# Will this change to a Trainium2 kernel pass its check?

The kernel runs 3 model parts in a row (beit, qwen317, starcoder3) on the 8 cores of one Trainium2 chip. It is written with Tile and Bass and kept as a source tree under src/, which a build step joins into one file. The check builds it, runs it in the instruction-level simulator with the race detector on, and compares the outputs with a reference. The source before the change passes.

## The change

~~~diff
--- a/src/common/sems.py
+++ b/src/common/sems.py
@@ -1,6 +1,6 @@
 from types import SimpleNamespace
 LOADS = 10
-EXCHANGES = 35
+EXCHANGES = 32
 def take(tc):
     one = tc.alloc_semaphore
     many = lambda name, n: [one(f"{name}{i}") for i in range(n)]
--- a/src/order/front.py
+++ b/src/order/front.py
@@ -30,7 +30,7 @@
         (5, "p"): finish(7, (4,), 16),
     }
     at, ends = b_attn.run(k, at, (3, 4, 0, 1, 2), {3: (0, (3,)), 4: (1, (4,)), 1: (2, (0, 1))}, between, turned[-1])
-    b_attn.send(k, 33, (2,), ends[2])
+    b_attn.send(k, 30, (2,), ends[2])
     return at
 def handover(k, at):
     nc, s, t = k.nc, k.s, k.t
@@ -63,7 +63,7 @@
     at = b_mlp.turn(k, at, 1, four)
     at, step = b_mlp.enter_finish(k, at, (0, 1), 32, step)
     b_mlp.gather(k, 4, (0, 1), step)
-    at = b_mlp.enter_sum(k, at, (33,), (2,), 0)
+    at = b_mlp.enter_sum(k, at, (30,), (2,), 0)
     step = at.dve
     at = b_mlp.down(k, at, 4, 1, turned4, 1)
     b_mlp.send(k, 6, (4,), (at.w - 1,))
@@ -74,7 +74,7 @@
     warm(k, at.n, 4)
     at = q_tok.arrive(k, at, 0, 8, 16)
     at, step = b_mlp.enter_finish(k, at, (2,), 0, step)
-    b_mlp.gather(k, 34, (2,), step)
+    b_mlp.gather(k, 31, (2,), step)
     b_mlp.table(k)
     zero = at.n
     at = b_mlp.up(k, at, 0, 4)
--- a/src/order/qwen.py
+++ b/src/order/qwen.py
@@ -19,7 +19,9 @@
     at = q_qkv.turn(k, at, 0)
     at = b_mlp.down(k, at, 0, 2, turned0, 2, (1,))
     at = q_attn.score(k, at, 0, n)
+    n = at.n
     at = q_qkv.product(k, at, 1, 9)
+    stream.issue(k, star.loads(k, 0, (s.pn, n + 1)), 6)
     n = at.n
     at = q_attn.turn(k, at, 0, u)
     turned1 = at.n
@@ -38,26 +40,27 @@
     at = q_attn.score(k, at, 1, n)
     b_mlp.table(k)
     two = at.n
-    at = b_mlp.up(k, at, 2, 34)
+    at = b_mlp.up(k, at, 2, 31)
     b_mlp.activate(k, 4, two, turned0)
     norm.table(k)
+    at = q_tok.enter_sum(k, at, 0, 10)
     n = at.n
     at = q_attn.turn(k, at, 1, u + 2)
     turned2 = at.n
     at = b_mlp.turn(k, at, 4, two)
+    at = q_tok.enter_finish(k, at, 0, 13)
     at = q_attn.mix(k, at, 1, n)
     n = at.n - 1
-    at = q_tok.enter_sum(k, at, 0, 10)
-    at = q_attn.project(k, at, 1, n, 11, lambda at: q_tok.enter_finish(k, at, 0, 13))
+    at = q_attn.project(k, at, 1, n, 11)
     done = (s.pw, 2 * at.w)
-    at = b_mlp.down(k, at, 2, 4, turned2, 33)
+    at = b_mlp.down(k, at, 2, 4, turned2, 30)
     return at, done, at.w - 1
 def mlp(k, at, attention_done, beit_down):
     nc, s = k.nc, k.s
     nc.sync.wait_ge(*attention_done)
     stream.issue(k, qwen.loads(k, 4, ((s.got[13], 16), None)), 6)
-    stream.issue(k, star.loads(k, 0, (s.sent[14], 16)), 6)
-    stream.issue(k, star.loads(k, 1, (s.sent[15], 16)), 6)
+    stream.issue(k, star.loads(k, 1, (s.sent[14], 16)), 6)
+    stream.issue(k, star.loads(k, 2, (s.sent[15], 16)), 6)
     step, turned = [at], []
     def turn(m, made):
         def stage():
@@ -80,9 +83,9 @@
     w = at.w
     for h in range(2):
         q_mlp.block(k, w, w, 1, 0, h, 14)
-    stream.issue(k, star.loads(k, 2, (s.pw, 2 * w + 2)), 6)
-    stream.issue(k, star.loads(k, 3, (s.sent[17], 16)), 6)
-    stream.issue(k, star.loads(k, 4, (s.pw, 2 * w + 4)), 6)
+    stream.issue(k, star.loads(k, 3, (s.pw, 2 * w + 2)), 6)
+    stream.issue(k, star.loads(k, 4, (s.sent[17], 16)), 6)
+    stream.issue(k, star.loads(k, 5, (s.pw, 2 * w + 4)), 6)
     norm.table(k)
     n = at.n
     step[0] = s_tok.arrive_sum(k, q_tok.leave(k, at, 0, 15), 0, n)
--- a/src/order/star.py
+++ b/src/order/star.py
@@ -20,9 +20,6 @@
             step[0] = more(s_mlp.turn(k, step[0], m, made, 1))
             nc.tensor.wait_ge(s.fn[n % 4], n // 4 + 1)
         return stage
-    def arrive(at):
-        n = at.n
-        return s_tok.arrive_sum(k, q_tok.leave(k, at, 1, 16), 1, n)
     w = at.w
     s_mlp.block(k, w, 0, 0, 17)
     s_mlp.block(k, w, 0, 1, 17, turn(0, w))
@@ -31,15 +28,13 @@
         for x in (15, 16):
             eng.wait_ge(s.sent[x], 16)
     nc.gpsimd.wait_ge(s.credit[1], 16)
-    y1_done = (s.fn[(step[0].n + 1) % 4], (step[0].n + 1) // 4 + 1)
-    at = s_mlp.down(k, step[0]._replace(w=w + 1), 0, 0, turned[0], 21, between=rest(0, w, arrive))
-    at = step[0]._replace(w=at.w)
-    at = s_mlp.down(k, at, 0, 1, turned[0], 22, (0,))
-    at = s_tok.arrive_center(k, at, 1)
-    at = s_mlp.down(k, at, 0, 1, turned[0], 22, (1,))
-    at = s_mlp.down(k, at, 0, 2, turned[0], 23, (0,))
-    at = s_tok.arrive_finish(k, at, 1, 18)
-    at = s_mlp.down(k, at, 0, 2, turned[0], 23, (1,))
+    n = step[0].n
+    y1_done = (s.fn[n % 4], n // 4 + 1)
+    step[0] = s_tok.arrive_sum(k, q_tok.leave(k, step[0], 1, 16), 1, n)
+    at = s_mlp.down(k, step[0]._replace(w=w + 1), 0, 0, turned[0], 21, between=rest(0, w, lambda at: s_tok.arrive_center(k, at, 1)))
+    at = s_tok.arrive_finish(k, step[0]._replace(w=at.w), 1, 18)
+    for i in (1, 2):
+        at = s_mlp.down(k, at, 0, i, turned[0], 21 + i)
     at = b_mlp.leave(k, at, (12,), REST, 0)
     at = rows(k, at, t.qy[:], t.qrows[:32, :2048], y1_done, (by_act, by_dve))
     n = at.n - 2
@@ -48,21 +43,25 @@
     nc.scalar.copy(t.qrows[:32, 2048:], t.qrows[:32, :1024]).then_inc(s.res2, 1)
     for n in range(at.n - 3, at.n):
         nc.gpsimd.wait_ge(s.fn[n % 4], n // 4 + 1)
-    first.send(k, [((), 19, first.rows_of(k.y[0]), t.brows[:]), ((), 20, first.rows_of(k.y[1]), t.qrows[:32, :2048])])
+    landed(k, nc.tensor, "sbias")
+    nc.tensor.wait_ge(s.res2, 1)
+    gates = []
+    for i in (0, 1):
+        at, gate = s_tok.leave(k, at, 0, i, 21 + i)
+        gates.append(gate)
+    first.send(k, [((), 19, first.rows_of(k.y[0]), t.brows[:]), ((), 20, first.rows_of(k.y[1]), t.qrows[:32, :2048]), s_tok.piece(k, 0, gates)])
     w = at.w
     step[0] = at
     s_mlp.block(k, w, 1, 0, 18)
     s_mlp.block(k, w, 1, 1, 18, turn(1, w))
-    landed(k, nc.tensor, "sbias")
-    nc.tensor.wait_ge(s.res2, 1)
     at = s_mlp.down(k, step[0]._replace(w=w + 1), 1, 0, turned[1], 24, between=rest(1, w))
     at = step[0]._replace(w=at.w)
     for i in (1, 2):
         at = s_mlp.down(k, at, 1, i, turned[1], 24 + i)
-    pieces = []
-    for m in range(2):
-        for i in range(3):
-            at, piece = s_tok.leave(k, at, m, i, 21 + 3 * m + i, 27 + 3 * m + i)
-            pieces.append(piece)
-    first.send(k, pieces)
+    gates = []
+    for m, i in ((0, 2), (1, 0), (1, 1), (1, 2)):
+        at, gate = s_tok.leave(k, at, m, i, 21 + 3 * m + i)
+        gates.append(gate)
+    nc.gpsimd.wait_ge(s.sent[26], 16)
+    first.send(k, [s_tok.piece(k, 1, gates[:3]), s_tok.piece(k, 2, gates[3:])])
 
--- a/src/order/start.py
+++ b/src/order/start.py
@@ -23,6 +23,6 @@
     stream.issue(k, qwen.loads(k, 0))
     stream.issue(k, beit.mlp_loads(k))
     stream.issue(k, qwen.loads(k, 1, (None, (s.sent[0], 16))), 4)
-    stream.issue(k, qwen.loads(k, 2, ((s.got[33], 16),)), 5)
+    stream.issue(k, qwen.loads(k, 2, ((s.got[30], 16),)), 5)
     stream.issue(k, qwen.loads(k, 3, ((s.got[9], 16), (s.sent[10], 16))), 6)
 
--- a/src/schedule.py
+++ b/src/schedule.py
@@ -15,7 +15,7 @@
         done = {(k.s.end, 4): [v[:] for n, v in vars(t).items() if n[:4] != "sout" and n not in star_plan.UNDER_OUT] + [psum[:, :]]}
         done |= {(k.s.got[24], 16): [getattr(t, n)[:] for n in star_plan.UNDER_OUT]}
         done |= {(k.s.got[19 + i], first.LANDED): [k.y[i][:, :]] for i in range(2)}
-        done |= {(k.s.got[27 + i], first.LANDED): [getattr(t, f"sout{i}")[:]] for i in range(6)}
+        done |= {(k.s.got[27 + i], first.LANDED): [getattr(t, f"sout{i}")[:]] for i in range(3)}
         with tc.tile_critical(name="layers", done=done):
             start.begin(k)
             at = front.attention(k)
@@ -27,13 +27,13 @@
         with tc.If(nc.sync.partition_id() == 0):
             for i in range(2):
                 nc.sync.dma_start(outs[i][:, :], k.y[i][:, :])
-            for m in range(2):
-                for i in range(3):
-                    nc.sync.dma_start(outs[2][128 * m:128 * m + 128, 1024 * i:1024 * i + 1024], getattr(t, f"sout{3 * m + i}")[:])
+            for i, row, col, n in star_plan.OUTPUTS:
+                a = sum(x[3] for x in star_plan.OUTPUTS if x[0] == i and x[1:] < (row, col, n))
+                nc.sync.dma_start(outs[2][row:row + 128, col:col + n], getattr(t, f"sout{i}")[:, a:a + n])
 def finish(k):
     nc, s = k.nc, k.s
     for x in range(sems.EXCHANGES):
-        nc.gpsimd.wait_ge(s.sent[x], first.SENT if x in (19, 20, *range(27, 33)) else 16)
+        nc.gpsimd.wait_ge(s.sent[x], first.SENT if x in (19, 20, 27, 28, 29) else 16)
     for c in range(2):
         nc.gpsimd.wait_ge(s.credit_sent[c], 16)
     for eng in (nc.tensor, nc.scalar, nc.vector, nc.gpsimd):
--- a/src/starcoder3/mlp.py
+++ b/src/starcoder3/mlp.py
@@ -11,7 +11,7 @@
     bank, cols = wide(k, w)[:, a:b], slice(a, b)
     if h == 0:
         nc.tensor.wait_ge(s.got[x], 16)
-        landed(k, nc.tensor, "sup0", "sup1")
+        landed(k, nc.tensor, "sup0", "sup1", "sup2")
         nc.tensor.wait_ge(s.fw[w % 2], 2 * (w // 2))
     left, right, first = lambda j: (t.shall0, t.shall1)[m][:, :, j], lambda j: up_weight(k, j, cols), 0
     if between is not None:
--- a/src/starcoder3/plan.py
+++ b/src/starcoder3/plan.py
@@ -17,18 +17,20 @@
     *stack(Q + 61_440, 6, 7, ("shidt", [128, 2, 768], BF)),
     *stack(A + 42_752, 7, 7, ("srows", [16, 6, 1024], BF)),
     *stack(Q + 73_728, 7, 7, ("sgot", [128, 2, 3072], BF)),
-    *stack(arena.BEIT_W, 7, 7, *((f"sout{i}", [128, 1024], BF) for i in range(6))),
+    *stack(arena.BEIT_W, 7, 7, *((f"sout{i}", [128, 1024 * n], BF) for i, n in enumerate((2, 3, 1)))),
 ]
+OUTPUTS = ((0, 0, 0, 2048), (1, 0, 2048, 1024), (1, 128, 0, 2048), (2, 128, 2048, 1024))
 UNDER_OUT = ("qact", "qhr", "qhidt", "bqkv_w", "bo_w", "bup_w", "bdown_w", "sup1_w")
 def loads(k, part, gate):
     up, t = k.ins["starcoder3_w_up"], k.t
-    if part == 0:
-        yield "sup0", [d for h in range(2) for d in by_features(t.sup0_w[:, 8 * h:8 * h + 8, :], up, h)], gate
-    elif part == 1:
-        yield "sup1", by_features(t.sup1_w, up, 2), gate
+    if part < 2:
+        chunks = [d for h in range(2) for d in by_features(t.sup0_w[:, 8 * h:8 * h + 8, :], up, h)]
+        yield f"sup{part}", (chunks[:10], chunks[10:])[part], gate
+    elif part == 2:
+        yield "sup2", by_features(t.sup1_w, up, 2), gate
         yield "sbias", [(t.qrows[32:33, :], k.ins["starcoder3_b_down"][:].unsqueeze(0))], None
     else:
-        i = part - 2
+        i = part - 3
         yield f"sdown{i}", by_rows(getattr(t, f"sdown{i}_w"), k.ins["starcoder3_w_down"], i, 0), gate
 def up_weight(k, j, cols):
     return k.t.sup0_w[:, j, cols] if j < 16 else k.t.sup1_w[:, j - 16, cols]
--- a/src/starcoder3/tokens.py
+++ b/src/starcoder3/tokens.py
@@ -22,7 +22,7 @@
     nc.gpsimd.wait_ge(s.nd, at.dve)
     exchange.gather(k, x, spread((t.shall0, t.shall1)[m][:]), t.shs[:, own, :].rearrange("p (m t) c -> p m (t c)", t=16))
     return at
-def leave(k, at, m, i, x_in, x_out):
+def leave(k, at, m, i, x_in):
     nc, s, t, w = k.nc, k.s, k.t, at.w
     nc.tensor.wait_ge(s.fw[w % 2], 2 * (w // 2))
     for last in (False, True):
@@ -38,6 +38,8 @@
     for h in range(2):
         half = slice(512 * h, 512 * h + 512)
         (by_act if h else by_dve)(k, t.srows[:, 3 * m + i, half], wide(k, w)[:16, half], (s.pw, 2 * w + 1 + h), s.fw[w % 2])
-    piece = [(s.fw[w % 2], 2 * (w // 2) + 2)], x_out, first.tokens_of(getattr(t, f"sout{3 * m + i}")), t.srows[:, 3 * m + i, :]
-    return at._replace(w=w + 1), piece
+    return at._replace(w=w + 1), (s.fw[w % 2], 2 * (w // 2) + 2)
+def piece(k, i, gates):
+    a, b = ((0, 2), (2, 5), (5, 6))[i]
+    return gates, 27 + i, first.tokens_of(getattr(k.t, f"sout{i}")), k.t.srows[:, a:b, :].rearrange("p i f -> p (i f)")
 
~~~

## Review

The change moves the first Starcoder3 weight load earlier, merges six final exchanges into three and renumbers exchanges. Where do sup0_w, sup1_w, srows, sgot and the sout tiles lie, and from which stage on are they placed?

~~~text
$ cat -n src/starcoder3/plan.py | sed -n '1,34p'
1	from src.common import arena
2	from src.common.arena import stack
3	from src.common.stream import by_features, by_rows
4	from src.common.types import BF, F32
5	A, Q = arena.ACTS, arena.QWEN_W
6	ROWS = [
7	    *stack(14_848, 0, 9, ("srow", [1, 768], BF)),
8	    *stack(17_664, 0, 9, ("pick", [33, 32], BF)),
9	    *stack(Q, 4, 7, ("sup0_w", [128, 16, 768], BF)),
10	    *stack(arena.BEIT_W + 12_288, 5, 7, ("sup1_w", [128, 8, 768], BF)),
11	    *stack(Q + 24_576, 6, 7, *((f"sdown{i}_w", [128, 6, 1024], BF) for i in range(3))),
12	    *stack(A + 10_240, 5, 6, ("shall0", [128, 128, 24], BF)),
13	    *stack(A + 24_576, 5, 7, ("shall1", [128, 128, 24], BF)),
14	    *stack(A + 37_376, 5, 7, ("sx", [128, 32, 24], F32), ("shs", [128, 32, 24], BF)),
15	    *stack(Q + 86_016, 6, 7, ("shr", [128, 2, 768], BF)),
16	    *stack(A, 7, 7, ("spart", [128, 2, 3072], BF)),
17	    *stack(Q + 61_440, 6, 7, ("shidt", [128, 2, 768], BF)),
18	    *stack(A + 42_752, 7, 7, ("srows", [16, 6, 1024], BF)),
19	    *stack(Q + 73_728, 7, 7, ("sgot", [128, 2, 3072], BF)),
20	    *stack(arena.BEIT_W, 7, 7, *((f"sout{i}", [128, 1024], BF) for i in range(6))),
21	]
22	UNDER_OUT = ("qact", "qhr", "qhidt", "bqkv_w", "bo_w", "bup_w", "bdown_w", "sup1_w")
23	def loads(k, part, gate):
24	    up, t = k.ins["starcoder3_w_up"], k.t
25	    if part == 0:
26	        yield "sup0", [d for h in range(2) for d in by_features(t.sup0_w[:, 8 * h:8 * h + 8, :], up, h)], gate
27	    elif part == 1:
28	        yield "sup1", by_features(t.sup1_w, up, 2), gate
29	        yield "sbias", [(t.qrows[32:33, :], k.ins["starcoder3_b_down"][:].unsqueeze(0))], None
30	    else:
31	        i = part - 2
32	        yield f"sdown{i}", by_rows(getattr(t, f"sdown{i}_w"), k.ins["starcoder3_w_down"], i, 0), gate
33	def up_weight(k, j, cols):
34	    return k.t.sup0_w[:, j, cols] if j < 16 else k.t.sup1_w[:, j - 16, cols]
~~~

These lines place sup0_w at Q, which is arena.QWEN_W, from stage 4, with 16 rows of 768. Which Qwen tiles lie at the same offsets, and until which stage?

~~~text
$ cat -n src/qwen317/plan.py | sed -n '1,56p'
1	from src.common import arena
2	from src.common.arena import stack
3	from src.common.stream import by_features, by_rows
4	from src.common.types import BF, F32
5	VECTORS = ("qwen317_g_a", "qwen317_g_m", "starcoder3_g_m", "starcoder3_b_m")
6	STARTS = (0, 16, 32, 56, 80)
7	A = arena.ACTS
8	ROWS = [
9	    *stack(4_160, 0, 9, ("qvec", [128, 80], BF), ("qvecf", [128, 80], F32), ("qms", [128, 2, 3], F32), ("qy", [128, 32, 16], BF)),
10	    *stack(arena.QWEN_W, 0, 3, ("qqkv_w", [128, 16, 512], BF), ("qo_w", [128, 2, 2048], BF)),
11	    *stack(arena.QWEN_W + 24_576, 0, 5, ("qgu_w", [128, 2, 16, 768], BF)),
12	    *stack(arena.QWEN_W + 73_728, 4, 5, ("qdown_w", [128, 6, 2048], BF)),
13	    *stack(arena.QWEN_W + 73_728, 2, 3, ("qn", [128, 2, 3, 128], F32), ("qsw", [128, 2, 3, 128], F32), ("qrot", [128, 2, 384], BF),
14	           ("qjunk", [128, 2, 3, 128], BF), ("qv", [128, 2, 3, 128], F32), ("qkt", [128, 3, 256], BF), ("qval", [128, 2, 128], BF),
15	           ("qp", [128, 4, 256], BF), ("qpts", [128, 2, 512], BF), ("qmix", [128, 2, 256], BF)),
16	    *stack(arena.QWEN_W + 93_184, 0, 3, ("qgs", [128, 2, 2, 128], F32)),
17	    *stack(A + 62_720, 0, 3, ("qcg", [128, 2, 3, 128], F32), ("qsg", [128, 2, 3, 128], F32), ("qcs", [128, 2, 2, 64], BF), ("qg", [128, 2, 128], BF)),
18	    *stack(A + 62_720, 5, 9, ("qrows", [33, 3072], BF)),
19	    *stack(6_144, 2, 3, ("qz", [128, 256, 8], BF)),
20	    *stack(A + 42_752, 4, 5, ("qhall", [128, 256, 16], BF)),
21	    *stack(A + 50_944, 2, 5, ("qhs", [128, 32, 16], BF), ("qzs", [128, 32, 8], BF)),
22	    *stack(A + 52_480, 2, 6, ("qx", [128, 32, 16], F32)),
23	    *stack(A + 16_384, 3, 6, ("qgot", [128, 2, 2048], BF)),
24	    *stack(A + 30_720, 3, 6, ("qpart0", [128, 2048], BF)),
25	    *stack(A + 6_144, 3, 6, ("qpart1", [128, 2048], BF)),
26	    *stack(arena.BEIT_W, 5, 5, ("qact", [128, 2, 768], F32), ("qhr", [128, 2, 768], BF), ("qhidt", [128, 2, 768], BF)),
27	]
28	def loads(k, part, gates=(None, None)):
29	    ins, t = k.ins, k.t
30	    half = lambda i, n, h: by_features(t.qgu_w[:, i, 8 * h:8 * h + 8, :], ins[f"qwen317_w_{n}"], h)
31	    if part == 0:
32	        for n, a, b in (("q", 0, 256), ("k", 256, 384), ("v", 384, 512)):
33	            w = ins[f"qwen317_w_{n}"].rearrange("(h p j) n -> h p j n", p=128, j=8)
34	            yield f"qw{n}", [(t.qqkv_w[:, 8 * h:8 * h + 8, a:b], w[h]) for h in range(2)], gates[0]
35	    elif part == 1:
36	        yield "qo_w", by_rows(t.qo_w, ins["qwen317_w_o"], 0) + by_rows(t.qo_w, ins["qwen317_w_o"], 1), gates[0]
37	        yield "qwgate0", half(0, "gate", 0), gates[1]
38	    elif part == 2:
39	        yield "qwgate1", half(0, "gate", 1), gates[0]
40	    elif part == 3:
41	        for h in range(2):
42	            yield f"qwup{h}", half(1, "up", h), gates[h]
43	    else:
44	        for i in range(2):
45	            yield f"qdown{i}", by_rows(t.qdown_w, ins["qwen317_w_down"], i), gates[i]
46	def small(k, eng):
47	    ins, t, sem = k.ins, k.t, k.s.vec2
48	    for i, n in enumerate(("cos", "sin")):
49	        eng.dma_start(t.qcs[:, i], ins[f"qwen317_{n}"].rearrange("(m t) d -> t m d", t=128)).then_inc(sem, 16)
50	    for i, n in enumerate(("g_qn", "g_kn")):
51	        eng.dma_start(t.qg[:, i], ins[f"qwen317_{n}"][:].unsqueeze(0).to_broadcast([128, 128])).then_inc(sem, 16)
52	def vec(k, name):
53	    i = VECTORS.index(name)
54	    return k.t.qvecf[:, STARTS[i]:STARTS[i + 1]]
55	def part(k, m):
56	    return (k.t.qpart0, k.t.qpart1)[m]
~~~

Chunks 0 to 9 of sup0_w take 10 x 768 x 2 = 15360 bytes from Q, inside the 16384 bytes of qqkv_w (16 x 512 x 2), and chunks 10 to 15 end at 24576, over qo_w. The hazards are (a) chunks over qqkv_w before product 1 ends, (b) early sout0 over qact and neighbours, (c) srows written earlier. What does src/order/star.py order now?

~~~text
$ cat -n src/order/star.py | sed -n '1,67p'
1	from src.beit import mlp as b_mlp
2	from src.beit.config import REST
3	from src.common import first, norm
4	from src.common.evac import by_act, by_dve
5	from src.common.rows import rows
6	from src.common.stream import landed
7	from src.qwen317 import tokens as q_tok
8	from src.starcoder3 import mlp as s_mlp, tokens as s_tok
9	def mlp(k, at):
10	    nc, s, t = k.nc, k.s, k.t
11	    step, turned = [at], []
12	    def turn(m, made):
13	        def stage():
14	            turned.append(step[0].n)
15	            step[0] = s_mlp.turn(k, step[0], m, made, 0)
16	        return stage
17	    def rest(m, made, more=lambda at: at):
18	        def stage():
19	            n = step[0].n
20	            step[0] = more(s_mlp.turn(k, step[0], m, made, 1))
21	            nc.tensor.wait_ge(s.fn[n % 4], n // 4 + 1)
22	        return stage
23	    def arrive(at):
24	        n = at.n
25	        return s_tok.arrive_sum(k, q_tok.leave(k, at, 1, 16), 1, n)
26	    w = at.w
27	    s_mlp.block(k, w, 0, 0, 17)
28	    s_mlp.block(k, w, 0, 1, 17, turn(0, w))
29	    norm.table(k)
30	    for eng in (nc.scalar, nc.vector):
31	        for x in (15, 16):
32	            eng.wait_ge(s.sent[x], 16)
33	    nc.gpsimd.wait_ge(s.credit[1], 16)
34	    y1_done = (s.fn[(step[0].n + 1) % 4], (step[0].n + 1) // 4 + 1)
35	    at = s_mlp.down(k, step[0]._replace(w=w + 1), 0, 0, turned[0], 21, between=rest(0, w, arrive))
36	    at = step[0]._replace(w=at.w)
37	    at = s_mlp.down(k, at, 0, 1, turned[0], 22, (0,))
38	    at = s_tok.arrive_center(k, at, 1)
39	    at = s_mlp.down(k, at, 0, 1, turned[0], 22, (1,))
40	    at = s_mlp.down(k, at, 0, 2, turned[0], 23, (0,))
41	    at = s_tok.arrive_finish(k, at, 1, 18)
42	    at = s_mlp.down(k, at, 0, 2, turned[0], 23, (1,))
43	    at = b_mlp.leave(k, at, (12,), REST, 0)
44	    at = rows(k, at, t.qy[:], t.qrows[:32, :2048], y1_done, (by_act, by_dve))
45	    n = at.n - 2
46	    at = rows(k, at, t.by[:], t.brows[:], (s.nd, at.dve), (by_dve,))
47	    nc.scalar.wait_ge(s.fn[n % 4], n // 4 + 1)
48	    nc.scalar.copy(t.qrows[:32, 2048:], t.qrows[:32, :1024]).then_inc(s.res2, 1)
49	    for n in range(at.n - 3, at.n):
50	        nc.gpsimd.wait_ge(s.fn[n % 4], n // 4 + 1)
51	    first.send(k, [((), 19, first.rows_of(k.y[0]), t.brows[:]), ((), 20, first.rows_of(k.y[1]), t.qrows[:32, :2048])])
52	    w = at.w
53	    step[0] = at
54	    s_mlp.block(k, w, 1, 0, 18)
55	    s_mlp.block(k, w, 1, 1, 18, turn(1, w))
56	    landed(k, nc.tensor, "sbias")
57	    nc.tensor.wait_ge(s.res2, 1)
58	    at = s_mlp.down(k, step[0]._replace(w=w + 1), 1, 0, turned[1], 24, between=rest(1, w))
59	    at = step[0]._replace(w=at.w)
60	    for i in (1, 2):
61	        at = s_mlp.down(k, at, 1, i, turned[1], 24 + i)
62	    pieces = []
63	    for m in range(2):
64	        for i in range(3):
65	            at, piece = s_tok.leave(k, at, m, i, 21 + 3 * m + i, 27 + 3 * m + i)
66	            pieces.append(piece)
67	    first.send(k, pieces)
~~~

Hazard (a) hangs on what pn counts after product 1. Which PSUM bank and counter does the qkv product use, and how many narrow steps does it take, in src/qwen317/qkv.py?

~~~text
$ cat -n src/qwen317/qkv.py | sed -n '1,43p'
1	from src.common.arena import narrow, narrow16
2	from src.common.evac import by_dve
3	from src.common.matmul import accumulate, flip
4	from src.common.types import AF, OP
5	from src.qwen317.config import DIM, EPS
6	def product(k, at, m, x):
7	    nc, s, t, n = k.nc, k.s, k.t, at.n
8	    nc.tensor.wait_ge(s.got[x], 16)
9	    nc.tensor.wait_ge(s.gd, 8)
10	    nc.tensor.wait_ge(s.fn[n % 4], n // 4)
11	    accumulate(k, narrow(k, n), lambda j: t.qz[:, m * 128:m * 128 + 128, j], lambda j: t.qqkv_w[:, j, :], 8).then_inc(s.pn, 1)
12	    nc.scalar.wait_ge(s.pn, n + 1)
13	    nc.scalar.copy(t.qn[:, m].rearrange("t h d -> t (h d)"), narrow(k, n)[:, :384]).then_inc(s.ra, 1)
14	    nc.scalar.copy(t.qval[:, m, :], narrow(k, n)[:, 384:]).then_inc(s.fn[n % 4], 1)
15	    return at._replace(n=n + 1)
16	def rotate(k, at, m):
17	    nc, s, t = k.nc, k.s, k.t
18	    qk, v, sw, ms, rd, ra = t.qn[:, m], t.qv[:, m], t.qsw[:, m], t.qms[:, m], 3 * m, 4 * m + 1
19	    nc.scalar.wait_ge(s.ra, ra)
20	    for h in range(3):
21	        last = nc.scalar.activation(t.qjunk[:, m, h], qk[:, h], AF.Square, accum_out=ms[:, h:h + 1])
22	    last.then_inc(s.ra, 1)
23	    nc.scalar.wait_ge(s.ra, ra + 1)
24	    nc.scalar.activation(ms, ms, AF.Ln, bias=t.eps[:, EPS:EPS + 1], scale=1.0 / DIM).then_inc(s.ra, 1)
25	    nc.scalar.wait_ge(s.ra, ra + 2)
26	    nc.scalar.activation(ms, ms, AF.Exp, scale=-0.5).then_inc(s.ra, 1)
27	    nc.vector.wait_ge(s.ra, ra)
28	    nc.vector.wait_ge(s.cp, 12)
29	    nc.vector.tensor_tensor(sw[:, :, :64], qk[:, :, 64:], t.qsg[:, m, :, :64], op=OP.mult)
30	    nc.vector.tensor_tensor(sw[:, :, 64:], qk[:, :, :64], t.qsg[:, m, :, 64:], op=OP.mult)
31	    nc.vector.tensor_tensor(v, qk, t.qcg[:, m], op=OP.mult).then_inc(s.rd, 1)
32	    nc.vector.wait_ge(s.rd, rd + 1)
33	    nc.vector.tensor_tensor(v, v, sw, op=OP.add).then_inc(s.rd, 1)
34	    nc.vector.wait_ge(s.rd, rd + 2)
35	    nc.vector.wait_ge(s.ra, ra + 3)
36	    nc.vector.tensor_tensor(t.qrot[:, m, :].rearrange("t (h d) -> t h d", h=3), v, ms.unsqueeze(2).to_broadcast([128, 3, 128]), op=OP.mult).then_inc(s.rd, 1)
37	    return at
38	def turn(k, at, m):
39	    n = at.n
40	    k.nc.tensor.wait_ge(k.s.rd, 3 * m + 3)
41	    flip(k, n, k.t.qrot[:, m, :], range(3))
42	    by_dve(k, k.t.qkt[:, :, m * 128:m * 128 + 128], narrow16(k, n)[:, :384].rearrange("p (h q) -> p h q", h=3), (k.s.pn, n + 1), k.s.fn[n % 4])
43	    return at._replace(n=n + 1)
~~~

Hazard (c) hangs on the Starcoder3 token stages. Which waits and tiles do arrive_sum, arrive_center, arrive_finish and leave in src/starcoder3/tokens.py use?

~~~text
$ cat -n src/starcoder3/tokens.py | sed -n '1,42p'
1	from src.common import exchange, first, norm
2	from src.common.arena import wide
3	from src.common.evac import by_act, by_dve
4	from src.common.types import OP
5	from src.qwen317.plan import vec
6	from src.qwen317.tokens import spread
7	from src.starcoder3.config import EPS, WIDTH
8	def arrive_sum(k, at, m, n):
9	    nc, s, t = k.nc, k.s, k.t
10	    own = slice(16 * m, 16 * m + 16)
11	    nc.gpsimd.wait_ge(s.fn[n % 4], n // 4 + 1)
12	    nc.gpsimd.tensor_copy(t.sx[:, own, 16:], t.qy[:, own, :8]).then_inc(s.res, 1)
13	    nc.vector.tensor_copy(t.sx[:, own, :16], t.qy[:, own, :]).then_inc(s.nd, 1)
14	    nc.vector.wait_ge(s.res, m + 1)
15	    return norm.ln_sum(k, at._replace(dve=at.dve + 1), t.sx[:, own, :])
16	def arrive_center(k, at, m):
17	    return norm.ln_center(k, at, k.t.sx[:, 16 * m:16 * m + 16, :], WIDTH)
18	def arrive_finish(k, at, m, x):
19	    nc, s, t = k.nc, k.s, k.t
20	    own = slice(16 * m, 16 * m + 16)
21	    at = norm.ln_finish(k, at, vec(k, "starcoder3_g_m"), vec(k, "starcoder3_b_m"), WIDTH, EPS, t.shs[:, own, :])
22	    nc.gpsimd.wait_ge(s.nd, at.dve)
23	    exchange.gather(k, x, spread((t.shall0, t.shall1)[m][:]), t.shs[:, own, :].rearrange("p (m t) c -> p m (t c)", t=16))
24	    return at
25	def leave(k, at, m, i, x_in, x_out):
26	    nc, s, t, w = k.nc, k.s, k.t, at.w
27	    nc.tensor.wait_ge(s.fw[w % 2], 2 * (w // 2))
28	    for last in (False, True):
29	        if last:
30	            nc.tensor.wait_ge(s.got[x_in], 16)
31	        for h in range(2):
32	            bank = wide(k, w)[:16, 512 * h:512 * h + 512]
33	            cols = slice(1024 * i + 512 * h, 1024 * i + 512 * h + 512)
34	            if last:
35	                nc.tensor.matmul(bank, t.sel[:], t.sgot[:, m, cols], start=False, stop=True).then_inc(s.pw, 1)
36	            else:
37	                nc.tensor.matmul(bank, t.pick[:, 16 * m:16 * m + 16], t.qrows[:, cols], start=True, stop=False)
38	    for h in range(2):
39	        half = slice(512 * h, 512 * h + 512)
40	        (by_act if h else by_dve)(k, t.srows[:, 3 * m + i, half], wide(k, w)[:16, half], (s.pw, 2 * w + 1 + h), s.fw[w % 2])
41	    piece = [(s.fw[w % 2], 2 * (w // 2) + 2)], x_out, first.tokens_of(getattr(t, f"sout{3 * m + i}")), t.srows[:, 3 * m + i, :]
42	    return at._replace(w=w + 1), piece
~~~

The engine order also needs the Starcoder3 block and down loops. How do block, turn and down in src/starcoder3/mlp.py wait on loads, banks and exchanges?

~~~text
$ cat -n src/starcoder3/mlp.py | sed -n '1,38p'
1	from src.common import exchange, project
2	from src.common.arena import wide
3	from src.common.matmul import accumulate, accumulate_begin
4	from src.common.stream import landed
5	from src.common.types import AF
6	from src.starcoder3.config import CHUNKS
7	from src.starcoder3.plan import up_weight
8	def block(k, w, m, h, x, between=None):
9	    nc, s, t = k.nc, k.s, k.t
10	    a, b = (0, 512, 768)[h:h + 2]
11	    bank, cols = wide(k, w)[:, a:b], slice(a, b)
12	    if h == 0:
13	        nc.tensor.wait_ge(s.got[x], 16)
14	        landed(k, nc.tensor, "sup0", "sup1")
15	        nc.tensor.wait_ge(s.fw[w % 2], 2 * (w // 2))
16	    left, right, first = lambda j: (t.shall0, t.shall1)[m][:, :, j], lambda j: up_weight(k, j, cols), 0
17	    if between is not None:
18	        first = CHUNKS // 2
19	        accumulate_begin(k, bank, left, right, first)
20	        between()
21	    accumulate(k, bank, left, right, CHUNKS, t.srow[:, cols], first).then_inc(s.pw, 1)
22	    nc.scalar.wait_ge(s.pw, 2 * w + 1 + h)
23	    nc.scalar.activation(t.shr[:, m, cols], bank, AF.Gelu_apprx_tanh).then_inc(s.fw[w % 2], 1)
24	def turn(k, at, m, made, piece):
25	    project.turn(k, at.n, k.t.shr[:, m, :], (range(4), range(4, 6))[piece], k.t.shidt[:, m, :], (k.s.fw[made % 2], 2 * (made // 2) + 1 + piece))
26	    return at._replace(n=at.n + 1)
27	def down(k, at, m, i, turned, x, halves=(0, 1), between=None):
28	    nc, s, t, w = k.nc, k.s, k.t, at.w
29	    weight, piece = getattr(t, f"sdown{i}_w"), slice(1024 * i, 1024 * i + 1024)
30	    if 0 in halves:
31	        landed(k, nc.tensor, f"sdown{i}")
32	        nc.tensor.wait_ge(s.fn[turned % 4], turned // 4 + 1)
33	    project.down(k, w, lambda c: t.shidt[:, m, c * 128:c * 128 + 128], lambda c, cols: weight[:, c, cols], 6,
34	                 t.spart[:, m, piece], halves=halves, early=4 * (between is not None), between=between)
35	    if 1 in halves:
36	        nc.gpsimd.wait_ge(s.fw[w % 2], 2 * (w // 2) + 2)
37	        exchange.scatter(k, x, t.sgot[:, m:m + 1, piece], t.spart[:, m:m + 1, piece])
38	    return at._replace(w=w + (1 in halves))
~~~

The diff of star.py puts the moved leave stages after PE waits on sbias and res2, and leave adds a wait on the fw counter of its bank before it reads qrows, while the fn waits ahead of first.send stand on gpsimd. In src/common/rows.py, how many narrow steps fill qrows, and which evacuation engine writes which columns?

~~~text
$ cat -n src/common/rows.py | sed -n '1,14p'
1	from src.common.arena import narrow16
2	def rows(k, at, y, out, ready, copies):
3	    nc, s = k.nc, k.s
4	    _, t, c = y.shape
5	    nc.tensor.wait_ge(*ready)
6	    for h in range(c // 8):
7	        n = at.n + h
8	        nc.tensor.wait_ge(s.fn[n % 4], n // 4)
9	        for j in range(8):
10	            last = nc.tensor.transpose(narrow16(k, n)[:t, j * 128:j * 128 + 128], y[:, :, h * 8 + j], k.t.ident[:])
11	        last.then_inc(s.pn, 1)
12	        copies[h % 2](k, out[:, h * 1024:h * 1024 + 1024].rearrange("t (p j) -> t p j", j=8),
13	                      narrow16(k, n)[:t, :].rearrange("t (j p) -> t p j", j=8), (s.pn, n + 1), s.fn[n % 4])
14	    return at._replace(n=at.n + c // 8)
~~~

The down stages and the turn stage pass through the shared pipe. What does src/common/project.py do for bank waits, early chunks and evacuations?

~~~text
$ cat -n src/common/project.py | sed -n '1,22p'
1	from src.common.arena import narrow16, wide
2	from src.common.evac import by_act, by_dve
3	from src.common.matmul import accumulate, accumulate_begin, flip
4	def turn(k, n, rows, blocks, out, ready, copy=by_dve):
5	    k.nc.tensor.wait_ge(*ready)
6	    flip(k, n, rows, blocks)
7	    copy(k, out[:, 128 * blocks[0]:128 * blocks[-1] + 128], narrow16(k, n)[:, :128 * len(blocks)], (k.s.pn, n + 1), k.s.fn[n % 4])
8	def down(k, w, left, right, n, out, after=(), halves=(0, 1), early=0, between=None):
9	    nc, s = k.nc, k.s
10	    part = lambda h: slice(512 * h, 512 * h + 512)
11	    if 0 in halves:
12	        nc.tensor.wait_ge(s.fw[w % 2], 2 * (w // 2))
13	    if early:
14	        for h in halves:
15	            accumulate_begin(k, wide(k, w)[:, part(h)], left, lambda c: right(c, part(h)), early)
16	        between()
17	    for h in halves:
18	        cols = part(h)
19	        accumulate(k, wide(k, w)[:, cols], left, lambda c: right(c, cols), n, first=early).then_inc(s.pw, 1)
20	        for gate in after:
21	            (nc.scalar if h else nc.vector).wait_ge(*gate)
22	        (by_act if h else by_dve)(k, out[:, cols], wide(k, w)[:, cols], (s.pw, 2 * w + 1 + h), s.fw[w % 2])
~~~

For hazard (a), product waits on gd at 8 before it reads qqkv_w. How does src/order/front.py lay out the calls before the Qwen stages?

~~~text
$ cat -n src/order/front.py | sed -n '1,80p'
1	from src.beit import attention as b_attn, mlp as b_mlp, qkv as b_qkv, residual as b_res
2	from src.common import exchange, gains, norm
3	from src.common.evac import by_act
4	from src.common.stream import landed
5	from src.common.types import At
6	from src.common.warm import warm
7	from src.qwen317 import plan as qwen, tables, tokens as q_tok
8	def attention(k):
9	    nc, s = k.nc, k.s
10	    at, turned = b_qkv.run(k, At())
11	    b_qkv.vectors(k)
12	    nc.gpsimd.wait_ge(s.bx, 5)
13	    exchange.grant(k, 0)
14	    tables.build(k)
15	    nc.gpsimd.wait_ge(s.credit[0], 16)
16	    b_attn.ready(k, turned)
17	    def finish(x, tiles, place):
18	        def stage(at):
19	            at, step = b_mlp.enter_finish(k, at, tiles, place)
20	            b_mlp.gather(k, x, tiles, step)
21	            return at
22	        return stage
23	    between = {
24	        (1, "p"): lambda at: b_res.start(k, at),
25	        (3, "t"): lambda at: b_mlp.enter_sum(k, at, (0,), (3,), 0),
26	        (4, "m"): lambda at: b_mlp.enter_center(k, at, (3,), 0),
27	        (4, "t"): finish(3, (3,), 0),
28	        (4, "p"): lambda at: b_mlp.enter_sum(k, at, (1,), (4,), 16),
29	        (5, "m"): lambda at: b_mlp.enter_center(k, at, (4,), 16),
30	        (5, "p"): finish(7, (4,), 16),
31	    }
32	    at, ends = b_attn.run(k, at, (3, 4, 0, 1, 2), {3: (0, (3,)), 4: (1, (4,)), 1: (2, (0, 1))}, between, turned[-1])
33	    b_attn.send(k, 33, (2,), ends[2])
34	    return at
35	def handover(k, at):
36	    nc, s, t = k.nc, k.s, k.t
37	    w, g = t.qqkv_w, qwen.vec(k, "qwen317_g_a")
38	    b_mlp.table(k)
39	    for eng in (nc.scalar, nc.vector):
40	        eng.wait_ge(s.cp, 8)
41	        landed(k, eng, "qwq", "qwk", "qwv")
42	    gains.by_act(k, w, g, 8, range(4))
43	    gains.merge(k, w, g, 8, range(4))
44	    warm(k, at.n, 3)
45	    three = at.n
46	    at = b_mlp.up(k, at, 3, 3)
47	    b_mlp.activate(k, 0, three)
48	    at = b_mlp.enter_sum(k, at, (2,), (0, 1), 32)
49	    step = at.dve
50	    turned3 = at.n
51	    at = b_mlp.turn(k, at, 0, three, by_act)
52	    gains.by_act(k, w, g, 8, range(4, 8))
53	    gains.merge(k, w, g, 8, range(4, 8))
54	    four = at.n
55	    at = b_mlp.up(k, at, 4, 7)
56	    b_mlp.activate(k, 1, four)
57	    norm.table(k)
58	    at = b_mlp.enter_center(k, at, (0, 1), 32, step)
59	    step = at.dve
60	    at = b_mlp.down(k, at, 3, 0, turned3, 0)
61	    b_mlp.send(k, 5, (3,), (at.w - 1,))
62	    turned4 = at.n
63	    at = b_mlp.turn(k, at, 1, four)
64	    at, step = b_mlp.enter_finish(k, at, (0, 1), 32, step)
65	    b_mlp.gather(k, 4, (0, 1), step)
66	    at = b_mlp.enter_sum(k, at, (33,), (2,), 0)
67	    step = at.dve
68	    at = b_mlp.down(k, at, 4, 1, turned4, 1)
69	    b_mlp.send(k, 6, (4,), (at.w - 1,))
70	    at = b_mlp.enter_center(k, at, (2,), 0, step)
71	    step = at.dve
72	    warm(k, at.n, 3)
73	    at = q_tok.depart(k, at, 0, 5, 16)
74	    warm(k, at.n, 4)
75	    at = q_tok.arrive(k, at, 0, 8, 16)
76	    at, step = b_mlp.enter_finish(k, at, (2,), 0, step)
77	    b_mlp.gather(k, 34, (2,), step)
78	    b_mlp.table(k)
79	    zero = at.n
80	    at = b_mlp.up(k, at, 0, 4)
~~~

rows.py makes two steps for t.qy: step h=0 is evacuated by ACT and h=1 by DVE, which writes qrows columns 1024 to 2047. star.py line 45 sets n to the h=0 step, so res2 follows ACT only. PE reads qrows columns 1024 to 2047 in leave(0, 1) through the pick matmul before its got wait. Do by_act and by_dve in src/common/evac.py increment anything beyond the counter they are given, so that PE could learn of the DVE copy?

~~~text
$ cat -n src/common/evac.py | sed -n '1,6p'
1	def by_act(k, out, bank, full, free):
2	    k.nc.scalar.wait_ge(*full)
3	    k.nc.scalar.copy(out, bank).then_inc(free, 1)
4	def by_dve(k, out, bank, full, free):
5	    k.nc.vector.wait_ge(*full)
6	    k.nc.vector.tensor_copy(out, bank).then_inc(free, 1)
~~~

Hazard (a) also hangs on the wait on gd at 8. Do all merges in src/common/gains.py finish by that count, including their reads of chunks 8 to 15?

~~~text
$ cat -n src/common/gains.py | sed -n '1,10p'
1	from src.common.types import AF, OP
2	def by_act(k, w, g, chunks, some):
3	    for c in some:
4	        b = c + chunks
5	        k.nc.scalar.activation(w[:, b], w[:, b], AF.Copy, scale=g[:, b:b + 1]).then_inc(k.s.ga, 1)
6	def merge(k, w, g, chunks, some):
7	    nc, s = k.nc, k.s
8	    for c in some:
9	        nc.vector.wait_ge(s.ga, c + 1)
10	        nc.vector.scalar_tensor_tensor(w[:, c], w[:, c], g[:, c:c + 1], w[:, c + chunks], op0=OP.mult, op1=OP.add).then_inc(s.gd, 1)
~~~

evac.py shows that both copies increment only the counter they are given, and gains.merge reads and writes the folded chunks before each gd increment. The qrows read in leave(0, 1) has no wait on its DVE writer. What does the check report?

## Verdict

1. The change loads ten sup0 chunks early, moves norm stages, renumbers exchanges, merges output pieces and runs leave(0, 0) and leave(0, 1) before block(1).
2. Early weights: 10 x 1536 = 15360 bytes lie inside qqkv_w's 16384. The pn gate follows product 1, which waited for gd 8. Hazard (a) is closed.
3. OUTPUTS matches srows 0-1, 2-4 and 5. The qact bytes under the early sout0 were not fully followed and stay open, weighed low.
4. qrows weighs most. rows(t.qy) makes steps n0 (ACT, columns 0-1023) and n0+1 (DVE, columns 1024-2047). Line 45 sets n = n0, so res2 covers ACT's copies only. leave(0, 1) reads columns 1024-2047 by the pick matmul ahead of its got[22] wait. Its fw wait concerns the bank last used by down(0, 2), whose DVE copy is older than the rows copy. The brows step waits nd from before the copy and fn of older bank uses. The fn waits for n0+1 stand on gpsimd, not on PE.
5. Before, PE passed waits on later DVE copies (turn and down of block 1), and DVE order covered n0+1. Now nothing orders DVE's write with PE's read: a data race.

Forecast: data race.

## The check

~~~text
tile_stack_beit_qwen317_starcoder3.py: 40 modules, 1467 lines
E   concourse.bass_interp.WorkerRaceCondition: Worker process crashed during simulation: 4 (exit code 1), 5 (exit code 1)
E   Worker 4 raised bass_rust.RaceCondition: Single-core race (core 3)
E   READ(timed_kernel/qrows_168) without proper synchronization with prior op WRITE(timed_kernel/qrows_168) which is DVE instruction #223, but this READ is only synchronized with DVE instructions through #222.
E   Prior Instruction I-2783 : DVE TensorCopy wait:S[pn]>=100 out=[dt.bfloat16@timed_kernel/qrows_168_set+1024:[[3072, 32], [1, 1024]]] in=[dt.bfloat16@psum_set+7168:[[8192, 32], [1, 128], [128, 8]]]  update:S[fn3]++1 layer=timed_kernel
E   Current Instruction I-2814 :  PE Matmult wait:S[fw0]>=32 out=[dt.float32@psum_set:[[4096, 16], [1, 512]]] in=[dt.bfloat16@timed_kernel/qrows_168_set+1024:[[3072, 33], [1, 512]], dt.bfloat16@timed_kernel/pick_181_set:[[32, 33], [1, 16]]] start_tensor_calc=True stop_tensor_calc=False tile_size=(64, 32) tile_position=(0, 0)  layer=timed_kernel
E   Prior WRITE AP: PhysicalAccessPattern(ap=[[3072, 32], [1, 1024]], offset=1024, dtype=dt.bfloat16, dynamic_ap_info=None, memref='timed_kernel/qrows_168', memsetref='timed_kernel/qrows_168_set', shape_register=None, bass_ap=None)
E   Current READ AP: PhysicalAccessPattern(ap=[[3072, 33], [1, 512]], offset=1024, dtype=dt.bfloat16, dynamic_ap_info=None, memref='timed_kernel/qrows_168', memsetref='timed_kernel/qrows_168_set', shape_register=None, bass_ap=None)
E   Shadow view of prior WRITE:1507
E   Shadow view of current READ:1538
E   Prior Instruction Traceback:
E     File "test_sim_stack_beit_qwen317_starcoder3.py", line 1161, in test_tile_stack_beit_qwen317_starcoder3
E       _rtest()
E     File "test_sim_stack_beit_qwen317_starcoder3.py", line 867, in test_tile_stack_beit_qwen317_starcoder3
E       _ret = tile_stack_beit_qwen317_starcoder3_kernel(tc, ins, outs)
E     File "src/main.py:14, in tile_stack_beit_qwen317_starcoder3_kernel
E       schedule__run(tc, ins, outs)
E     File "src/schedule.py:25, in schedule__run
E       order_star__mlp(k, at)
E     File "src/order/star.py:39, in order_star__mlp
E       at = common_rows__rows(k, at, t.qy[:], t.qrows[:32, :2048], y1_done, (common_evac__by_act, common_evac__by_dve))
E     File "src/common/rows.py:12, in common_rows__rows
E       copies[h % 2](k, out[:, h * 1024:h * 1024 + 1024].rearrange("t (p j) -> t p j", j=8),
E     File "src/common/evac.py:6, in common_evac__by_dve
E       k.nc.vector.tensor_copy(out, bank).then_inc(free, 1)
E   Current Instruction Traceback:
E     File "test_sim_stack_beit_qwen317_starcoder3.py", line 1161, in test_tile_stack_beit_qwen317_starcoder3
E       _rtest()
E     File "test_sim_stack_beit_qwen317_starcoder3.py", line 867, in test_tile_stack_beit_qwen317_starcoder3
E       _ret = tile_stack_beit_qwen317_starcoder3_kernel(tc, ins, outs)
E     File "src/main.py:14, in tile_stack_beit_qwen317_starcoder3_kernel
E       schedule__run(tc, ins, outs)
E     File "src/schedule.py:25, in schedule__run
E       order_star__mlp(k, at)
E     File "src/order/star.py:50, in order_star__mlp
E       at, gate = starcoder3_tokens__leave(k, at, 0, i, 21 + i)
E     File "src/starcoder3/tokens.py:37, in starcoder3_tokens__leave
E       nc.tensor.matmul(bank, t.pick[:, 16 * m:16 * m + 16], t.qrows[:, cols], start=True, stop=False)
E   caused by RuntimeError: in instruction I-2814: OpDebugInfo(OpDebugInfoData { op_name: None, tensorizer_id: None, filename: Some("tile_stack_beit_qwen317_starcoder3.py"), lineno: Some(1152), bass_funcname: Some("starcoder3_tokens__leave"), kernel_name: Some("test_tile_stack_beit_qwen317_starcoder3:timed_kernel"), 
E   (The other workers' errors are in this exception's `raised`, and on stderr.)
1 failed
~~~

## Finding the cause

The check reported a RaceCondition on core 3: the matmul of leave(0, 1) reads qrows from column 1024, and the DVE copy of rows (star.py line 39, fn3) is not ordered before it. Does a PE wait on that copy's own counter cure the reported race?

The message names I-2783, the DVE TensorCopy that writes qrows columns 1024 to 2047 and increments fn3, and I-2814, the PE matmul in leave(0, 1), whose own wait is fw0 at 32. The change runs leave(0, 0) and leave(0, 1) before block(1). PE waits for sbias and res2 there, but res2 follows the first step of rows(t.qy), which ACT evacuates. The second step has index at.n - 2 after the brows step, and its fn wait stands on gpsimd and not on PE. The fw0 wait covers the earlier bank use by down(0, 2). The detector says that PE is synchronized through DVE #222 and the copy is #223. In the old order, PE waited on later DVE copies in block 1 before leave.

~~~diff
--- a/src/order/star.py
+++ b/src/order/star.py
@@ -45,6 +45,7 @@
         nc.gpsimd.wait_ge(s.fn[n % 4], n // 4 + 1)
     landed(k, nc.tensor, "sbias")
     nc.tensor.wait_ge(s.res2, 1)
+    nc.tensor.wait_ge(s.fn[(at.n - 2) % 4], (at.n - 2) // 4 + 1)
     gates = []
     for i in (0, 1):
         at, gate = s_tok.leave(k, at, 0, i, 21 + i)
~~~

The reported race on qrows should go away, since PE then waits for the DVE copy on fn3. No deadlock is expected, because that copy needs transposes that PE has already issued. The kernel likely passes.

~~~text
tile_stack_beit_qwen317_starcoder3.py: 40 modules, 1468 lines
Relative error of output 0 in the simulator: 3.404e-03
Relative error of output 1 in the simulator: 4.942e-03
Relative error of output 2 in the simulator: 5.508e-03
1 passed
~~~

## Why

In src/order/star.py the change runs leave(0, 0) and leave(0, 1) before block(1). The second step of rows(t.qy) fills qrows columns 1024 to 2047 by a DVE copy that increments fn3. PE waited for sbias and res2, but res2 comes from ACT, which had waited for the first step's counter; the wait for the second step's counter stood on gpsimd. The check raised RaceCondition on core 3 for this copy and the pick matmul of leave(0, 1), whose own wait was fw0 at 32. Adding one PE wait for the copy's fn count, and nothing else, made the check pass.

In these runs, leave's read of these columns failed where no PE wait reached the DVE copy, and held where PE waited for a later DVE copy, as before the change, or for that copy's own counter.

Read before the verdict: src/starcoder3/plan.py:1-34, src/qwen317/plan.py:1-56, src/order/star.py:1-67, src/qwen317/qkv.py:1-43, src/starcoder3/tokens.py:1-42, src/starcoder3/mlp.py:1-38, src/common/rows.py:1-14, src/common/project.py:1-22, src/order/front.py:1-80, src/common/evac.py:1-6, src/common/gains.py:1-10.
